# Will this change to a Trainium2 kernel pass its check?

The kernel runs 3 model parts in a row (w2v, aftf, olmo1) on the 8 cores of one Trainium2 chip. It is written with Tile and Bass and kept as a source tree under src/, which a build step joins into one file. The check builds it, runs it in the instruction-level simulator with the race detector on, and compares the outputs with a reference. The source before the change passes.

## The change

~~~diff
--- a/src/common/consts.py
+++ b/src/common/consts.py
@@ -4,7 +4,6 @@
     "ident": (203 * KB, (128, 128), BF16, 0, 17),
     "power": (203 * KB + 256, (128, 8), F32, 0, 17),
     "warm": (203 * KB + 288, (128, 8), F32, 0, 17),
-    "held": (203 * KB + 320, (1, 8), F32, 0, 17),
     "ones": (204 * KB, (1, 512), BF16, 0, 17),
     "ident_f": (64 * KB + 512, (128, 128), F32, 0, 0),
 }
--- a/src/common/exchange.py
+++ b/src/common/exchange.py
@@ -10,10 +10,6 @@
         K.round = (cc, iter(cc.sems))
         yield
         assert next(K.round[1], None) is None, "the round has transfers left"
-def hold(K, s, mark):
-    s.pool.wait(mark)
-    s.pool.tick(K.nc.gpsimd.memset(K.A["held"][:, :], 0.0))
-    s.last(s.pool, K.A["held"])
 def send(K, dst, src, later, **how):
     cc, sems = K.round
     arrived = next(sems)
--- a/src/olmo1/gateup.py
+++ b/src/olmo1/gateup.py
@@ -1,7 +1,6 @@
-from src.common import exchange
 from src.common.section import section
 from src.common.types import ACTF, ALU
-def quarter(K, q, loads=(), hold=False):
+def quarter(K, q, loads=()):
     nc, a = K.nc, K.A
     z, hid = a["z3_d"], a[f"hid3_s{q}"]
     half = q // 2
@@ -25,6 +24,4 @@
             s.free(done, a.pair[j], sg)
         s.last(s.pe, z)
         s.last(s.dve, hid)
-        if hold:
-            exchange.hold(K, s, full)
 
--- a/src/schedule.py
+++ b/src/schedule.py
@@ -94,7 +94,7 @@
         mlp.run(K, C, downs=range(4, 8))
         scatter(K, "p2_0_d1", "p2_0_s1")
         mlp.run(K, B, downs=(2, 3, 4))
-        finish.run(K, C, ("stg2", 2), olmo1_load.gate_up(K, "gate11") + olmo1_load.down(K, "dn00"))
+        finish.run(K, C, ("stg2", 2), olmo1_load.gate_up(K, "gate11") + olmo1_load.down(K, "dn00", "dn01"))
         olmo1_enter.run(K, a["y2"])
         mlp.run(K, B, downs=(5, 6))
         olmo1_enter.columns(K)
@@ -108,10 +108,10 @@
         olmo1_fold.steps(K, fold)
         warm.run(K, 20)
         z3()
-        for q in range(2):
-            gateup.quarter(K, q, () if q else olmo1_load.down(K, "dn01", "dn10", "dn11"), hold=q == 1)
         scatter(K, "pB_d0", "pB_s0")
         scatter(K, "pB_d1", "pB_s1")
+        for q in range(2):
+            gateup.quarter(K, q, () if q else olmo1_load.down(K, "dn10", "dn11"))
     names = ("p2_1_d0", "p2_1_d1", "p3_d0", "p3_d1", "y0_root", "y1_root1", "y2_root0", "y2_root1")
     with exchange.round_of(K, 8, *names):
         for q in range(2, 4):
~~~

## Review

The change moves two scatters ahead of the gateup quarters, deletes the hold guard and its tile, and moves the dn01 load to an earlier point. What does src/schedule.py place around the moved lines, and which rounds, tiles and loads surround them?

~~~text
$ cat -n src/schedule.py | sed -n '60,139p'
60	        mlp.run(K, A, downs=range(4, 8))
61	        pA = scatter(K, "pA_d1", "pA_s1", later=True)
62	        attend.steps(K, both, 5)
63	        pA()
64	        scatter(K, "mixB_d", "mixB_s")
65	        aftf_load.cast(K)
66	    with exchange.round_of(K, 5, "x1_d", "hB_d", "mix2_d", "h2_d0", "h2_d1"):
67	        finish.run(K, A, ("stg2", 0))
68	        enter.run(K, a["yA"])
69	        project.matmuls(K, B)
70	        project.columns(K, aftf_groups.ENTER)
71	        x1 = gather(K, "x1_d", "x1_s", later=True)
72	        project.norm(K, B)
73	        project.columns(K, B)
74	        x1()
75	        gather(K, "hB_d", "hB_s")
76	        tables.load(K, ACTF.Exp)
77	        near.flip(K)
78	        warm.run(K, 20)
79	        mix.run(K, aftf_load.late(K) + olmo1_load.gate_up(K, "up11"))
80	        scatter(K, "mix2_d", "mix2_s")
81	        mlp.run(K, B, (0, 1))
82	        project.matmuls(K, P, olmo1_load.gate_up(K, "up10", "gate10"))
83	        project.norm(K, P)
84	        mlp.run(K, B, (2,))
85	        for p in (C, D):
86	            project.columns(K, p)
87	            gather(K, p.hd, p.h)
88	        mlp.run(K, B, (3,), (0, 1))
89	        fold = olmo1_fold.Fold(K, 1)
90	        olmo1_fold.steps(K, fold, 8)
91	    with exchange.round_of(K, 7, "p2_0_d0", "p2_0_d1", "z3_d", "pB_d0", "pB_d1", "y0_root", "y1_root0"):
92	        mlp.run(K, C, range(4), range(4))
93	        scatter(K, "p2_0_d0", "p2_0_s0")
94	        mlp.run(K, C, downs=range(4, 8))
95	        scatter(K, "p2_0_d1", "p2_0_s1")
96	        mlp.run(K, B, downs=(2, 3, 4))
97	        finish.run(K, C, ("stg2", 2), olmo1_load.gate_up(K, "gate11") + olmo1_load.down(K, "dn00"))
98	        olmo1_enter.run(K, a["y2"])
99	        mlp.run(K, B, downs=(5, 6))
100	        olmo1_enter.columns(K)
101	        z3 = gather(K, "z3_d", "z3_s", later=True)
102	        stores.send_stripes(K, a["y0_root"], w2v.A.stripes, a["yA"])
103	        stores.send_rows(K, a["y1_root0"], a["y2"][0:32, :])
104	        mlp.run(K, B, downs=(7,))
105	        mlp.run(K, D, range(4))
106	        down.residual(K)
107	        tables.load(K, ACTF.Silu)
108	        olmo1_fold.steps(K, fold)
109	        warm.run(K, 20)
110	        z3()
111	        for q in range(2):
112	            gateup.quarter(K, q, () if q else olmo1_load.down(K, "dn01", "dn10", "dn11"), hold=q == 1)
113	        scatter(K, "pB_d0", "pB_s0")
114	        scatter(K, "pB_d1", "pB_s1")
115	    names = ("p2_1_d0", "p2_1_d1", "p3_d0", "p3_d1", "y0_root", "y1_root1", "y2_root0", "y2_root1")
116	    with exchange.round_of(K, 8, *names):
117	        for q in range(2, 4):
118	            gateup.quarter(K, q)
119	        stores.store(K, *stores.stripe_moves(K, a["y0_root"], w2v.A.stripes), (K.outs[1][0:256, :], a["y1_root0"][:, :]))
120	        mlp.run(K, D, downs=range(8))
121	        scatter(K, "p2_1_d0", "p2_1_s0")
122	        scatter(K, "p2_1_d1", "p2_1_s1")
123	        finish.run(K, B)
124	        stores.send_stripes(K, a["y0_root"], w2v.B.stripes, a["yB"])
125	        for c in range(4):
126	            down.part(K, c)
127	            if c % 2:
128	                scatter(K, f"p3_d{c // 2}", f"p3_s{c // 2}")
129	        stores.store(K, *stores.stripe_moves(K, a["y0_root"], w2v.B.stripes))
130	        down.total(K, 0)
131	        stores.send_rows(K, a["y2_root0"], a["y3"][:, 0:1024])
132	        finish.run(K, D)
133	        stores.send_rows(K, a["y1_root1"], a["y2"][32:64, :])
134	        stores.store(K, (K.outs[2][:, 0:1024], a["y2_root0"][:, :]))
135	        down.total(K, 1)
136	        stores.send_rows(K, a["y2_root1"], a["y3"][:, 1024:2048])
137	    stores.store(K, (K.outs[1][256:512, :], a["y1_root1"][:, :]))
138	    stores.store(K, (K.outs[2][:, 1024:2048], a["y2_root1"][:, :]))
139	def gather(K, dst, src, later=False):
~~~

The lines show the pB scatters as the last transfers of a seven-name round, after quarters 0 and 1 in the old order, with dn01 loaded in quarter 0. How does src/common/exchange.py hand out semaphores and send?

~~~text
$ cat -n src/common/exchange.py | sed -n '1,70p'
1	from contextlib import contextmanager
2	from concourse import mybir
3	from concourse.replica_groups import get_cc_xor_peer_info
4	from src.common.section import whole
5	from src.common.types import CORES, GROUPS
6	@contextmanager
7	def round_of(K, transfers, *filled):
8	    outs = [whole(K.A[n]) for n in filled]
9	    with K.tc.collective(replica_groups=GROUPS, shared_outs=outs, sems=transfers) as cc:
10	        K.round = (cc, iter(cc.sems))
11	        yield
12	        assert next(K.round[1], None) is None, "the round has transfers left"
13	def hold(K, s, mark):
14	    s.pool.wait(mark)
15	    s.pool.tick(K.nc.gpsimd.memset(K.A["held"][:, :], 0.0))
16	    s.last(s.pool, K.A["held"])
17	def send(K, dst, src, later, **how):
18	    cc, sems = K.round
19	    arrived = next(sems)
20	    with K.nc.named_scope("send_" + src.tensor.name):
21	        inc = cc.remote_dma_broadcast_einops(dst, src, remote_sem=arrived, **how)
22	        if later:
23	            return lambda: cc.wait_inc(arrived, inc, acquire=[dst], block_collective=True)
24	        cc.wait_inc(arrived, inc, acquire=[dst])
25	def gather(K, dst, src, later=False):
26	    flat = src if len(src.shape) == 2 else src.rearrange("p k t -> p (k t)")
27	    return send(K, dst, flat, later, repeat="R p c -> S p R c")
28	def scatter(K, dst, src, later=False):
29	    return send(K, dst, src, later, rearrange="R p S c -> S p R c")
30	def to_root(K, dst, parts):
31	    cc, sems = K.round
32	    arrived = next(sems)
33	    for place, src in parts(0):
34	        K.nc.scalar.dma_start(out=place, in_=src)
35	    for arm in K.tc.SwitchCoreId([mybir.EngineType.Pool], n=128):
36	        rank = arm.logical % CORES
37	        if rank:
38	            peer = get_cc_xor_peer_info(arm.logical, rank)
39	            for place, src in parts(rank):
40	                cc.remote_dma(place, src, remote_sem=arrived, pid=peer.peer_pid, routing_id=peer.peer_routing_id, dma_engine_mask=peer.peer_dma_mask)
41	        else:
42	            masks = [get_cc_xor_peer_info(arm.logical + r, r).peer_dma_mask for r in range(1, CORES)]
43	            cc.wait_entry_barrier(synchronizes=[whole(dst)])
44	            cc.wait_inc(arrived, len(parts(0)) * sum(m.bit_count() for m in masks), acquire=[whole(dst)])
~~~

exchange.py waits for arrivals on a semaphore of its round. Where are the pB, dn, z3_d and held tiles named and placed in src/?

~~~text
$ grep -rnE 'pB_|dn|z3_d|"held"|\bhold\b|p2_0_|p2_1_' src
src/olmo1/down.py:11:                    dn, hid = a[f"dn{j // 4}{j // 2 % 2}"], a[f"hid3_s{j // 2}"]
src/olmo1/down.py:12:                    step = nc.tensor.matmul(ps[:, 256 * n : 256 * n + 256], lhsT=dn[:, j % 2, cols], rhs=hid[:, j % 2, :], start=j == 0, stop=j == 7)
src/olmo1/down.py:13:                    s.last(s.pe, dn, hid)
src/olmo1/gateup.py:4:def quarter(K, q, loads=(), hold=False):
src/olmo1/gateup.py:6:    z, hid = a["z3_d"], a[f"hid3_s{q}"]
src/olmo1/gateup.py:28:        if hold:
src/olmo1/gateup.py:29:            exchange.hold(K, s, full)
src/olmo1/plan.py:5:DOWN = {"dn00": (70, 13), "dn01": (78, 13), "dn10": (165, 16), "dn11": (26, 16)}
src/olmo1/plan.py:12:    "z3_d": (135 * KB, (128, 8, 256), BF16, 11, 16),
src/schedule.py:91:    with exchange.round_of(K, 7, "p2_0_d0", "p2_0_d1", "z3_d", "pB_d0", "pB_d1", "y0_root", "y1_root0"):
src/schedule.py:93:        scatter(K, "p2_0_d0", "p2_0_s0")
src/schedule.py:95:        scatter(K, "p2_0_d1", "p2_0_s1")
src/schedule.py:97:        finish.run(K, C, ("stg2", 2), olmo1_load.gate_up(K, "gate11") + olmo1_load.down(K, "dn00"))
src/schedule.py:101:        z3 = gather(K, "z3_d", "z3_s", later=True)
src/schedule.py:112:            gateup.quarter(K, q, () if q else olmo1_load.down(K, "dn01", "dn10", "dn11"), hold=q == 1)
src/schedule.py:113:        scatter(K, "pB_d0", "pB_s0")
src/schedule.py:114:        scatter(K, "pB_d1", "pB_s1")
src/schedule.py:115:    names = ("p2_1_d0", "p2_1_d1", "p3_d0", "p3_d1", "y0_root", "y1_root1", "y2_root0", "y2_root1")
src/schedule.py:121:        scatter(K, "p2_1_d0", "p2_1_s0")
src/schedule.py:122:        scatter(K, "p2_1_d1", "p2_1_s1")
src/common/mlp.py:33:    w, hid = a[p.wdn], a[p.hid]
src/common/consts.py:7:    "held": (203 * KB + 320, (1, 8), F32, 0, 17),
src/common/exchange.py:13:def hold(K, s, mark):
src/common/exchange.py:15:    s.pool.tick(K.nc.gpsimd.memset(K.A["held"][:, :], 0.0))
src/common/exchange.py:16:    s.last(s.pool, K.A["held"])
src/aftf/groups.py:8:        wdn="wdn2", ps=f"p2_{h}_s", pd=f"p2_{h}_d", x="xC", y="y2",
src/aftf/plan.py:10:    "wdn2": (34 * KB, (128, 4, 1024), BF16, 0, 14),
src/aftf/load.py:20:        blocked(K, "wdn2", "aftf_w_mdown"),
src/w2v/groups.py:8:        after="bd1", banks=banks, hd=f"h{n}_d", wup="wup1", hid="hid" + n, bup=BUP, wdn="wdn1", ps=f"p{n}_s", pd=f"p{n}_d", y="y" + n, at=0,
src/w2v/plan.py:24:    "wdn1": (94 * KB, (128, 4, 1024), BF16, 0, 11),
src/w2v/plan.py:41:    **{f"pB_s{h}": (181 * KB + 6144 * h, (128, 8, 384), BF16, 11, 13) for h in range(2)},
src/w2v/plan.py:42:    **{f"pB_d{h}": (143 * KB + 6144 * h, (128, 8, 384), BF16, 11, 13) for h in range(2)},
src/w2v/load.py:22:    return [blocked(K, "wo1", "w2v_w_o"), folded(K, "wup1", "w2v_w_up"), blocked(K, "wdn1", "w2v_w_down")]
~~~

The grep shows DOWN at line 5 and z3_d at line 12 of src/olmo1/plan.py. Which olmo1 tiles lie at which offsets and phases?

~~~text
$ cat -n src/olmo1/plan.py | sed -n '1,50p'
1	from src.common.types import BF16, F32
2	KB = 1024
3	AT = {"gate00": 0, "gate01": 8, "up00": 46, "up01": 54, "gate10": 16, "gate11": 54, "up10": 8, "up11": 54}
4	SPAN = {"gate00": (2, 15), "up00": (2, 15), "gate01": (2, 8), "up01": (2, 8), "gate10": (11, 16), "up10": (9, 16), "gate11": (13, 15), "up11": (9, 12)}
5	DOWN = {"dn00": (70, 13), "dn01": (78, 13), "dn10": (165, 16), "dn11": (26, 16)}
6	PLAN = {
7	    **{n: (o * KB, (128, 8, 512), BF16, *SPAN[n]) for n, o in AT.items()},
8	    **{n: (o * KB, (128, 2, 2048), BF16, since, 17) for n, (o, since) in DOWN.items()},
9	    **{f"ft0{i}": ((16 + i) * KB, (128, 512), BF16, 6, 8) for i in range(3)},
10	    **{f"ft1{i}": ((102 + i) * KB, (128, 512), BF16, 9, 15) for i in range(3)},
11	    "z3_s": (67 * KB, (128, 8, 32), BF16, 15, 16),
12	    "z3_d": (135 * KB, (128, 8, 256), BF16, 11, 16),
13	    **{f"hid3_s{q}": ((62 + q) * KB, (128, 2, 256), BF16, 16, 17) for q in range(4)},
14	    "sg0": (193 * KB, (128, 256), F32, 16, 16),
15	    "sg1": (194 * KB, (128, 256), F32, 16, 16),
16	    "y1T": (66 * KB, (128, 256), BF16, 15, 17),
17	    **{f"p3_s{h}": ((102, 114)[h] * KB, (128, 8, 256), BF16, 17, 17) for h in range(2)},
18	    **{f"p3_d{h}": ((127 + 4 * h) * KB, (128, 8, 256), BF16, 16, 17) for h in range(2)},
19	    **{f"y3T{h}": ((67 * KB + 512, 66 * KB + 512)[h], (128, 256), BF16, 17, 17) for h in range(2)},
20	    "y3": (121 * KB, (32, 2048), BF16, 17, 17),
21	    "vec3": (197 * KB + 320, (128, 16), F32, 0, 15),
22	    "vec3_b": (197 * KB + 384, (128, 16), BF16, 0, 5),
23	}
~~~

The grep shows wdn2 at 34 KB in src/aftf/plan.py line 10. Which aftf tiles lie near 78 KB, 135 KB or 143 KB in phases 11 to 13?

~~~text
$ cat -n src/aftf/plan.py | sed -n '1,50p'
1	from src.common.types import BF16, F32
2	KB = 1024
3	PLAN = {
4	    "pos": (42 * KB, (128, 4, 512), BF16, 0, 9),
5	    "nearT": (156 * KB + 256, (128, 1280), BF16, 0, 10),
6	    "wq2": (22 * KB, (128, 8, 128), BF16, 0, 10),
7	    "wk2": (24 * KB, (128, 8, 128), BF16, 0, 10),
8	    "wv2": (20 * KB, (128, 8, 128), BF16, 0, 10),
9	    "wup2": (26 * KB, (128, 8, 512), BF16, 0, 14),
10	    "wdn2": (34 * KB, (128, 4, 1024), BF16, 0, 14),
11	    "wo2": (70 * KB, (128, 8, 1024), BF16, 8, 12),
12	    "x1_s": (123 * KB + 512, (128, 8, 64), BF16, 8, 10),
13	    "x1_d": (135 * KB, (128, 8, 512), BF16, 7, 10),
14	    "heT": (62 * KB, (128, 512), BF16, 10, 10),
15	    "hvT": (63 * KB, (128, 512), BF16, 10, 10),
16	    "sig": (64 * KB, (128, 512), BF16, 10, 10),
17	    "heN": (65 * KB, (128, 4, 128), BF16, 10, 10),
18	    "hvN": (66 * KB, (128, 4, 128), BF16, 10, 10),
19	    "rden": (114 * KB, (128, 512), F32, 10, 10),
20	    "mix2_s": (119 * KB, (128, 8, 64), BF16, 10, 12),
21	    "mix2_d": (120 * KB, (128, 8, 64), BF16, 10, 12),
22	    "xC": (110 * KB, (64, 1024), F32, 8, 15),
23	    "zg2": (205 * KB, (64, 1024), BF16, 8, 15),
24	    **{f"h2_s{h}": (124 * KB + 512 + 512 * h, (128, 8, 32), BF16, 12, 14) for h in range(2)},
25	    **{f"h2_d{h}": ((127 + 4 * h) * KB, (128, 8, 256), BF16, 10, 14) for h in range(2)},
26	    **{f"hid2_{h}": ((155 + 2 * h) * KB, (128, 4, 256), BF16, 14, 14) for h in range(2)},
27	    **{f"p2_{h}_s{j}": ((165 + 8 * h + 2 * j) * KB, (128, 8, 128), BF16, 14, 15) for h in range(2) for j in range(2)},
28	    **{f"p2_{h}_d{j}": ((169 + 8 * h + 2 * j) * KB, (128, 8, 128), BF16, 10, 15) for h in range(2) for j in range(2)},
29	    "y2": (42 * KB, (64, 1024), BF16, 15, 17),
30	    "bo2": (199 * KB, (64, 1024), BF16, 5, 8),
31	    "bd2": (201 * KB, (64, 1024), BF16, 5, 15),
32	    "vec2": (197 * KB + 160, (128, 40), F32, 0, 15),
33	    "vec2_b": (198 * KB, (128, 40), BF16, 0, 7),
34	    "stg2": (197 * KB + 512, (128, 3, 16), F32, 4, 15),
35	    "negmax": (198 * KB + 512, (128, 8), F32, 0, 10),
36	    "bkrow": (198 * KB + 128, (1, 128), BF16, 0, 10),
37	}
~~~

The plans place dn01 at 78 KB from phase 13, over the wo2 area that ends at phase 12. Where do the libraries define collective, wait_inc, wait_entry_barrier and remote_dma_broadcast_einops, which exchange.py calls?

~~~text
$ grep -rnE 'def (tile_critical|collective|wait_inc|wait_entry_barrier|remote_dma\w*|SwitchCoreId|_?critical\w*)|class \w*(Collective|Critical)\w*' lib/concourse
(library or docs, not printed)
~~~

The grep in lib pointed to the collective method at line 2266 of lib/concourse/tile.py. What do its entry barrier, semaphores and exit order?

~~~text
$ cat -n lib/concourse/tile.py | sed -n '2266,2345p'
(library or docs, not printed)
~~~

The plans show pB_d at 143 KB and z3_d at 135 KB and no later phase for pB_d than 13. Does src/common/mlp.py, which the grep in src shows at line 33, list its reads of the gathered h2_d and weights as finished?

~~~text
$ cat -n src/common/mlp.py | sed -n '1,80p'
1	from src.common.section import section
2	from src.common.types import ACTF
3	def chunks(T):
4	    n = 8 if 8 * T <= 512 else 4
5	    return [(r, n) for r in range(0, 8, n)]
6	class Banks:
7	    def __init__(self, K, s):
8	        self.K, self.s, self.i, self.emptied = K, s, 0, []
9	    def take(self, n):
10	        self.s.pe.wait(*self.emptied[-2:-1] if self.i > 1 else ())
11	        self.i += 1
12	        return self.K.A.bank(6 + (self.i - 1) % 2)[:, 0:n]
13	    def give(self, mark):
14	        self.emptied.append(mark)
15	        return mark
16	def up(K, s, p, banks, tiles):
17	    nc, a, T = K.nc, K.A, p.T
18	    h, w, hid = a[p.hd], a[p.wup], a[p.hid]
19	    for j in tiles:
20	        for r0, nr in chunks(T):
21	            ps = banks.take(nr * T)
22	            for k in range(8):
23	                cols = h[:, r0 : r0 + nr, T * k : T * k + T]
24	                mm = nc.tensor.matmul(ps, lhsT=w[:, k, 128 * j : 128 * j + 128], rhs=cols, start=k == 0, stop=k == 7)
25	            s.act.wait(s.pe.tick(mm))
26	            b, out = a[p.vec][:, p.bup + j : p.bup + j + 1], hid[:, j, r0 * T : r0 * T + nr * T]
27	            s.last(s.pe, h, w)
28	            s.last(s.act, hid, a[p.vec], a.pair[3])
29	            banks.give(s.act.tick(nc.scalar.activation(out=out, in_=ps, func=ACTF.Gelu_apprx_tanh, bias=b)))
30	            yield
31	def down(K, s, p, banks, tiles):
32	    nc, a, T = K.nc, K.A, p.T
33	    w, hid = a[p.wdn], a[p.hid]
34	    s.pe.wait(*banks.emptied[-1:])
35	    for j in tiles:
36	        for r0, nr in chunks(T):
37	            ps = banks.take(nr * T)
38	            for k in range(4):
39	                mm = nc.tensor.matmul(ps, lhsT=w[:, k, 128 * j : 128 * j + 128], rhs=hid[:, k, r0 * T : r0 * T + nr * T], start=k == 0, stop=k == 3)
40	            e, copy = ((s.dve, nc.vector.tensor_copy), (s.act, nc.scalar.copy))[banks.i % 2]
41	            e.wait(s.pe.tick(mm))
42	            out = a[f"{p.ps}{j // 4}"]
43	            s.last(s.pe, w, hid)
44	            s.last(e, out, a.pair[3])
45	            banks.give(e.tick(copy(out[:, r0 : r0 + nr, T * (j % 4) : T * (j % 4) + T], ps.rearrange("p (s t) -> p s t", t=T))))
46	            yield
47	def run(K, p, ups=(), downs=(), beside=None, loads=(), every=1):
48	    a = K.A
49	    with section(K, f"mlp_{p.hid}_{len(ups)}{len(downs)}") as s:
50	        banks = Banks(K, s)
51	        if beside:
52	            beside.into(s, (4,))
53	        for steps in (up(K, s, p, banks, ups), down(K, s, p, banks, downs)):
54	            for _ in steps:
55	                if banks.i == 1:
56	                    K.stream.put(K, s, loads, (s.pe, 1))
57	                if beside and banks.i % every == 0:
58	                    beside.step()
~~~

mlp lists h, w and hid, and the plan puts wo2 at 70 KB to 86 KB over dn00 and dn01. Where does src/ name wo2 or wo, manual order, pool use or SBUF placement outside the plans?

~~~text
$ grep -rnE 'wo2|wo1|\.wo\b|manual_schedule|issue_after|no_sync|add_manual_dep|declare_|gpsimd|\.pool\b|PLAN|alloc_semaphore|TileContext|priority' src
src/olmo1/plan.py:6:PLAN = {
src/olmo1/enter.py:12:        s.last(s.pool, a["power"])
src/olmo1/load.py:5:    K.nc.gpsimd.tensor_copy(K.A["vec3"][:, :], K.A["vec3_b"][:, :])
src/schedule.py:18:PLAN = {**consts.PLAN, **w2v_plan.PLAN, **aftf_plan.PLAN, **olmo1_plan.PLAN}
src/schedule.py:22:        K = Kernel(tc, ins, outs, arena.Arena(nc, slab, PLAN))
src/schedule.py:23:        with tc.manual_schedule():
src/common/section.py:2:ENGINES = ("tensor", "scalar", "vector", "gpsimd")
src/common/section.py:22:        self.pe, self.act, self.dve, self.pool = self.clocks
src/common/stream.py:5:        self.ring = [tc.alloc_semaphore(f"load{i}") for i in range(RING)]
src/common/project.py:27:        s.pool.wait(ready)
src/common/project.py:28:        s.pool.tick(nc.gpsimd.tensor_tensor(out=x[:, :], in0=x[:, :], in1=a[p.after][0:T, :], op=ALU.add))
src/common/project.py:30:        s.last(s.pool, x, a[p.scratch], a["power"], a[p.after])
src/common/consts.py:3:PLAN = {
src/common/consts.py:12:    K.nc.gpsimd.memset(K.A["power"][:, :], -0.5)
src/common/consts.py:15:    nc.gpsimd.memset(f[:, :], 0.0)
src/common/consts.py:16:    nc.gpsimd.affine_select(out=f[:, :], in_=f[:, :], pattern=[[-1, 128]], compare_op=ALU.not_equal, fill=1.0, base=0, channel_multiplier=1)
src/common/consts.py:17:    nc.gpsimd.tensor_copy(b[:, :], f[:, :])
src/common/consts.py:18:    nc.gpsimd.memset(K.A["ones"][:, :], 1.0)
src/common/exchange.py:14:    s.pool.wait(mark)
src/common/exchange.py:15:    s.pool.tick(K.nc.gpsimd.memset(K.A["held"][:, :], 0.0))
src/common/exchange.py:16:    s.last(s.pool, K.A["held"])
src/common/context.py:17:        self.sems = [self.tc.alloc_semaphore("steps_" + e) for e in ENGINES]
src/common/norms.py:10:    s.pool.wait(ready)
src/common/norms.py:11:    s.pool.wait(s.pool.tick(nc.gpsimd.tensor_scalar(out=v, in0=v, scalar1=float(eps), scalar2=None, op0=ALU.add)))
src/common/norms.py:12:    return s.pool.tick(nc.gpsimd.tensor_tensor(out=v, in0=v, in1=power, op=ALU.pow))
src/common/norms.py:14:    s.pool.wait(ready)
src/common/norms.py:15:    return s.pool.tick(nc.gpsimd.tensor_scalar(out=sc[:, 14:15], in0=sc[:, 0:1], scalar1=sc[:, 1:2], scalar2=-1.0, op0=ALU.mult, op1=ALU.mult))
src/aftf/groups.py:4:PROJECT = SimpleNamespace(T=MINE, mix="mix2_d", w="wo2", x="xC", z="zg2", scratch="stg2", row=1, eps=EPS, after="bd2")
src/aftf/near.py:14:            s.pool.wait(ready)
src/aftf/near.py:15:            s.pool.tick(nc.gpsimd.affine_select(out=diag, in_=diag, pattern=[[-1, 128]], compare_op=ALU.is_ge, fill=0.0, base=0, channel_multiplier=1))
src/aftf/near.py:17:        s.last(s.pool, pos)
src/aftf/plan.py:3:PLAN = {
src/aftf/plan.py:11:    "wo2": (70 * KB, (128, 8, 1024), BF16, 8, 12),
src/aftf/enter.py:12:        s.pool.tick(nc.gpsimd.tensor_tensor(out=a["xC"][:, :], in0=x[:, :], in1=a["bo2"][:, :], op=ALU.add))
src/aftf/enter.py:14:        s.last(s.pool, x, a["xC"], a["bo2"], a["power"])
src/aftf/load.py:13:    K.nc.gpsimd.tensor_copy(K.A["vec2"][:, 0:39], K.A["vec2_b"][:, 0:39])
src/aftf/load.py:23:    return [blocked(K, "wo2", "aftf_w_o")]
src/w2v/groups.py:7:        T=g.mine, mix=f"mix{n}_d", w="wo1", x="x" + n, z="zg", h=f"h{n}_s", scratch="stg1", row="AB".index(n), vec="vec1", gain=GM, bias=BM, eps=EPS,
src/w2v/plan.py:3:PLAN = {
src/w2v/plan.py:22:    "wo1": (70 * KB, (128, 8, 1024), BF16, 0, 7),
(43 lines in all)
~~~

The grep shows wo2 as the weights of PROJECT in src/aftf/groups.py, and src/common/project.py runs at line 82 of the schedule for group P. Does its section read and list the wo weights, and on which engine?

~~~text
$ cat -n src/common/project.py | sed -n '1,45p'
1	from src.common import norms
2	from src.common.section import section
3	from src.common.types import ACTF, ALU
4	def matmuls(K, p, loads=()):
5	    nc, a, T = K.nc, K.A, p.T
6	    mix, w = a[p.mix], a[p.w]
7	    with section(K, "project_" + p.x) as s:
8	        for half in range(2):
9	            for r in range(8):
10	                cols = slice(512 * half, 512 * half + 512)
11	                mm = nc.tensor.matmul(a.bank(2 * half)[0:T, :], lhsT=mix[:, r, :], rhs=w[:, r, cols], start=r == 0, stop=r == 7)
12	                if half == r == 0:
13	                    K.stream.put(K, s, loads, s.pe.tick(mm))
14	            s.free(s.pe.tick(mm), a.pair[half])
15	        s.last(s.pe, mix, w)
16	def norm(K, p):
17	    nc, a, T = K.nc, K.A, p.T
18	    x, z, sc = a[p.x], a[p.z], a[p.scratch][0:T, p.row, :]
19	    with section(K, "norm_" + p.x) as s:
20	        for half in range(2):
21	            ps, cols = a.bank(2 * half), slice(512 * half, 512 * half + 512)
22	            s.dve.wait(s.dve.tick(nc.vector.tensor_tensor(out=x[:, cols], in0=x[:, cols], in1=ps[0:T, :], op=ALU.add)))
23	            ready = s.dve.tick(nc.vector.bn_stats(out=sc[:, 2 + 6 * half : 8 + 6 * half], in_=x[:, cols]))
24	        ready = norms.rstd(s, nc, sc, p.eps, a["power"][0:T, 0:1], norms.mean_var(s, nc, sc, ready))
25	        s.dve.wait(ready)
26	        ready = s.dve.tick(norms.normalize(nc, z[0:T, :], x[:, :], sc))
27	        s.pool.wait(ready)
28	        s.pool.tick(nc.gpsimd.tensor_tensor(out=x[:, :], in0=x[:, :], in1=a[p.after][0:T, :], op=ALU.add))
29	        s.last(s.dve, z, a.pair[0], a.pair[1])
30	        s.last(s.pool, x, a[p.scratch], a["power"], a[p.after])
31	def columns(K, p):
32	    nc, a, T = K.nc, K.A, p.T
33	    z, h, vec = a[p.z], a[p.h], a[p.vec]
34	    with section(K, "columns_" + p.h) as s:
35	        for half, clock in enumerate((s.dve, s.act)):
36	            ps = a.half(p.banks[half])
37	            for k in range(4):
38	                x = z[p.at : p.at + T, :].rearrange("p (f k) -> p f k", k=8)[:, :, 4 * half + k]
39	                step = nc.tensor.transpose(ps[:, T * k : T * k + T], x, a["ident"][p.at : p.at + T, p.at : p.at + T])
40	            clock.wait(s.pe.tick(step))
41	            for k in range(4):
42	                c = 4 * half + k
43	                g, b = vec[:, p.gain + c : p.gain + c + 1], vec[:, p.bias + c : p.bias + c + 1]
44	                out, in_ = h[:, c, :], ps[:, T * k : T * k + T]
45	                if half:
~~~

The lib lines on the collective in lib/concourse/tile.py describe its allocation only in part. What does the ready signal of a round wait for on its shared_outs and on semaphore slots?

~~~text
$ cat -n lib/concourse/tile.py | sed -n '2345,2424p'
(library or docs, not printed)
~~~

The grep shows a manual schedule over the kernel, so written order holds on each engine; project reads and lists wo2 on PE. A comment at tile.py:2422 to 2424 has the ready signal wait for announced arrivals on two sets of slots, its own and those of the preceding collective with the same key, less what that collective settled. What else does the first step wait for?

~~~text
$ cat -n lib/concourse/tile.py | sed -n '2422,2500p'
(library or docs, not printed)
~~~

The lib lines show that, except on HBM pairs, the first step passes the shared buffers as its release, and that it also passes the slots to wait for, so the next round's entry likely does not lean on hold. The remaining question: does the changed kernel run clean in the simulator, with no race, no block and matching outputs?

## Verdict

1. The change puts both pB scatters ahead of quarters 0 and 1, removes hold, and moves the dn01 loads into finish for C. schedule.py:23 keeps written order per engine.
2. dn01 occupies 78 to 86 KB (olmo1/plan.py:5). In the plan lines read, wo1 and wo2 (70 to 86 KB) lie there. project.py:11 and 15 read wo2 on PE and list it, as dn00 already needs. The load order is unchanged.
3. Slots: pB still takes the last two of seven semaphores (exchange.py:19), because no transfer stands between the old and new place.
4. pB_s (181 to 193 KB) is listed by mlp.py:44 before line 105; sg0 starts at 193 KB. pB_d (143 to 155 KB) misses z3_d (135 to 139 KB).
5. Blocking: Pool waits for z3, then sends pB; the z3 sends precede that wait and need no pB. The quarters wait for nothing from pB.
6. The greatest risk is that hold covered the next round's ready signal. Outside HBM pairs that signal passes the shared buffers as its release; it waits for arrivals announced on its own slots and on those of the preceding collective with the same key, less what that collective settled (tile.py:2422 to 2424 and 2482 to 2490). p3_d (127 to 135 KB) overlies h2_d, whose reads mlp.py:27 lists.
7. The ring size of collective slots was not read; slot order is unchanged, so a fault there is unlikely.

Forecast: passes.

## The check

~~~text
tile_stack_w2v_aftf_olmo1.py: 38 modules, 1247 lines
Relative error of output 0 in the simulator: 3.564e-03
Relative error of output 1 in the simulator: 4.761e-03
Relative error of output 2 in the simulator: 5.818e-03
1 passed
~~~

## What the pass rests on

The run passed with relative errors of at most 5.818e-03, so the change is clean. The choice of dn01 at 78 KB, and not of dn11 at 26 KB on wup2, is the candidate that its early load rests on. Which weights do groups C and D name in src/aftf/groups.py?

~~~text
$ cat -n src/aftf/groups.py | sed -n '1,20p'
1	from types import SimpleNamespace
2	from src.aftf.config import BA, BM, BUP, EPS, GA, GM, MINE
3	ENTER = SimpleNamespace(T=MINE, at=0, z="zg2", h="x1_s", vec="vec2", gain=GA, bias=BA, banks=(4, 5))
4	PROJECT = SimpleNamespace(T=MINE, mix="mix2_d", w="wo2", x="xC", z="zg2", scratch="stg2", row=1, eps=EPS, after="bd2")
5	def stripe(h):
6	    return SimpleNamespace(
7	        T=32, at=32 * h, z="zg2", h=f"h2_s{h}", vec="vec2", gain=GM, bias=BM, banks=((4, 5), (0, 2))[h], hd=f"h2_d{h}", wup="wup2", hid=f"hid2_{h}", bup=BUP,
8	        wdn="wdn2", ps=f"p2_{h}_s", pd=f"p2_{h}_d", x="xC", y="y2",
9	    )
10	STRIPES = (stripe(0), stripe(1))
~~~

The plan puts wup2 at 26 KB for phases 0 to 14, and mlp.up reads a[p.wup] on PE. Where does src/ name wup2, and where do DOWN, dn01 and dn11 stand in the changed source?

~~~text
$ grep -rnE 'wup2|DOWN|dn01|dn11|down\(K|mlp\.run\(K, [CD]' src
src/olmo1/plan.py:5:DOWN = {"dn00": (70, 13), "dn01": (78, 13), "dn10": (165, 16), "dn11": (26, 16)}
src/olmo1/plan.py:8:    **{n: (o * KB, (128, 2, 2048), BF16, since, 17) for n, (o, since) in DOWN.items()},
src/olmo1/load.py:13:def down(K, *names):
src/schedule.py:92:        mlp.run(K, C, range(4), range(4))
src/schedule.py:94:        mlp.run(K, C, downs=range(4, 8))
src/schedule.py:97:        finish.run(K, C, ("stg2", 2), olmo1_load.gate_up(K, "gate11") + olmo1_load.down(K, "dn00", "dn01"))
src/schedule.py:105:        mlp.run(K, D, range(4))
src/schedule.py:114:            gateup.quarter(K, q, () if q else olmo1_load.down(K, "dn10", "dn11"))
src/schedule.py:120:        mlp.run(K, D, downs=range(8))
src/common/mlp.py:31:def down(K, s, p, banks, tiles):
src/common/mlp.py:53:        for steps in (up(K, s, p, banks, ups), down(K, s, p, banks, downs)):
src/aftf/groups.py:7:        T=32, at=32 * h, z="zg2", h=f"h2_s{h}", vec="vec2", gain=GM, bias=BM, banks=((4, 5), (0, 2))[h], hd=f"h2_d{h}", wup="wup2", hid=f"hid2_{h}", bup=BUP,
src/aftf/plan.py:9:    "wup2": (26 * KB, (128, 8, 512), BF16, 0, 14),
src/aftf/load.py:19:        folded(K, "wup2", "aftf_w_mup"),
~~~

The grep shows wup2 as the weights of both stripes in groups.py line 7 and D's up matmuls at schedule.py line 105, behind the dn01 load at line 97. With dn01 and dn11 exchanged in place, does the early load overwrite wup2 before D reads it, and how does the check report that?

The early load is safe because dn01 lies at 78 KB, on bytes whose earlier tensor wo2 is finished with, and not at 26 KB, on wup2. With dn01 and dn11 exchanged in DOWN, the stages of the plan should still pass its check, but the load at schedule.py:97 should overwrite wup2 before the up matmuls of D at line 105 read it. The likely failure is no race but a bad read: mlp.py:24 finds bytes last written through dn01.

~~~diff
--- a/src/olmo1/plan.py
+++ b/src/olmo1/plan.py
@@ -2,7 +2,7 @@
 KB = 1024
 AT = {"gate00": 0, "gate01": 8, "up00": 46, "up01": 54, "gate10": 16, "gate11": 54, "up10": 8, "up11": 54}
 SPAN = {"gate00": (2, 15), "up00": (2, 15), "gate01": (2, 8), "up01": (2, 8), "gate10": (11, 16), "up10": (9, 16), "gate11": (13, 15), "up11": (9, 12)}
-DOWN = {"dn00": (70, 13), "dn01": (78, 13), "dn10": (165, 16), "dn11": (26, 16)}
+DOWN = {"dn00": (70, 13), "dn01": (26, 16), "dn10": (165, 16), "dn11": (78, 13)}
 PLAN = {
     **{n: (o * KB, (128, 8, 512), BF16, *SPAN[n]) for n, o in AT.items()},
     **{n: (o * KB, (128, 2, 2048), BF16, since, 17) for n, (o, since) in DOWN.items()},
~~~

Bad read: the build should pass, and in the simulator the matmul at src/common/mlp.py line 24 is likely refused, because wup2 at 26 KB should then hold bytes written through dn01. There should be no deadlock and no race report.

~~~text
tile_stack_w2v_aftf_olmo1.py: 38 modules, 1247 lines
E   concourse.bass_interp.WorkerFailure: Worker process crashed during simulation: 1 (exit code 1), 2 (exit code 1), 3 (exit code 1), 4 (exit code 1), 5 (exit code 1), 6 (exit code 1), 7 (exit code 1), 8 (exit code 1)
E   Worker 1 raised RuntimeError: Attempt to read data for sbuf tensor timed_kernel/wup2_164 (id: 77) accessed memory that's potentially conflicting with
E     - timed_kernel/dn01_210 (debug: Some(OpDebugInfo(OpDebugInfoData { op_name: None, tensorizer_id: None, filename: Some("tile_stack_w2v_aftf_olmo1.py"), lineno: Some(396), bass_funcname: Some("common_arena__Arena.__init__"), kernel_name: Some("test_tile_stack_w2v_aftf_olmo1:timed_kernel"), 
E    [len(self.mem_ids) = 149]
E   caused by RuntimeError: in instruction I-2780: OpDebugInfo(OpDebugInfoData { op_name: None, tensorizer_id: None, filename: Some("tile_stack_w2v_aftf_olmo1.py"), lineno: Some(512), bass_funcname: Some("common_mlp__up"), kernel_name: Some("test_tile_stack_w2v_aftf_olmo1:timed_kernel/mlp_hid2_1_40"), 
E   (The other workers' errors are in this exception's `raised`, and on stderr.)
1 failed
~~~

## Why

The change passed. It writes the dn01 load at src/schedule.py line 97, ahead of D's up matmuls at line 105. src/olmo1/plan.py places dn01 at 78 KB, within wo2's 70 to 86 KB, and src/common/project.py reads wo2 at line 82 of the schedule, before that load; wup2, which D still reads, lies at 26 KB. The try exchanged the places of dn01 and dn11, and the check failed: worker 1's read of wup2 in common_mlp__up met memory potentially conflicting with dn01. That bears out the choice of bytes. The runs do not isolate the earlier pB scatters or the removal of hold, which passed together with it.

In these runs, a down-weight load onto wup2's bytes failed when written before D's up matmuls, and held when written after them.

Read before the verdict: src/schedule.py:60-139, src/common/exchange.py:1-70, src/olmo1/plan.py:1-50, src/aftf/plan.py:1-50, lib/concourse/tile.py:2266-2345, src/common/mlp.py:1-80, src/common/project.py:1-45, lib/concourse/tile.py:2345-2424, lib/concourse/tile.py:2422-2500.
